# Will this change to a Trainium2 kernel pass its check?

The kernel runs 4 model parts in a row (deberta, vae, musicgen, opt350) on the 8 cores of one Trainium2 chip. It is written with Tile and Bass and kept as a source tree under src/, which a build step joins into one file. The check builds it, runs it in the instruction-level simulator with the race detector on, and compares the outputs with a reference. The source before the change passes.

## The change

~~~diff
--- a/src/deberta/mlp.py
+++ b/src/deberta/mlp.py
@@ -27,9 +27,10 @@
         mean, rs = self.stats.finish(EPS)
         self.t = self.buf("t")
         normalize_halves(self.env, self.z, mean, rs, [self.t[:, at] for at in HALVES])
-    def attention_output(self, mix, x):
+    def attention_output(self, mix, x, fill):
         terms = [(self.env.consts.ident[:], x[:], None), *((mix[:, r, :], self.w["wo"][:, r, :], None) for r in range(8))]
         self._product(terms, 0)
+        fill()
         self._normalize()
         self.x1t = self.buf("x1T")
         gained_transpose(self.env, self.t, 128, KD, self.cols["g_a"], self.cols["b_a"], self.x1t)
@@ -51,10 +52,11 @@
             return emit
         groups = [Group(products(f), gelus(f), nc.scalar) for f in range(0, KF, PER)]
         pipeline(env, "up", groups, [env.banks("m") for _ in range(4)], [w, x, self.hid, self.cols.t])
-    def down(self, fill):
+    def down(self, fill, then):
         terms = [(self.x1t[:, k, :], self.env.consts.ident[:], 128 * k) for k in range(KD)]
         terms += [(self.hid[:, k, :], self.w["down"][:, k, :], None) for k in range(KF)]
         self._product(terms, 1, fill)
+        then()
         self._normalize()
     def result(self, out, ready):
         env, nc = self.env, self.env.nc
--- a/src/schedule.py
+++ b/src/schedule.py
@@ -2,7 +2,7 @@
 from src.common.arena import Arena, Banks
 from src.common.consts import Consts, buffers
 from src.common.stream import Stream
-from src.common.weave import Filler
+from src.common.weave import PE, Filler
 from src.deberta import layer as deberta
 from src.deberta.plan import BUFFERS as DEBERTA
 from src.musicgen import layer as musicgen
@@ -47,20 +47,22 @@
     hold = env.stream.hold
     d.project()
     d.attend()
-    hold(d.mix_main[:])
+    hold(d.mix_rest[:])
     v.w.convs()
     v.w.projections()
     m.weights.outputs()
-    d.main.attention_output(d.mix_main, d.own_main)
+    rest = Filler(env.tc)
+    rest.add(d.rest.attention_output(d.mix_rest, d.own_rest))
+    d.main.attention_output(d.mix_main, d.own_main, lambda: rest.step(2, PE))
     v.prepare()
     d.main.up()
-    rest = Filler(env.tc)
-    rest.add(d.rest.attention_output(d.mix_rest, d.own_rest))
-    d.main.down(rest.step)
-    rest.drain()
+    def behind_down():
+        rest.drain()
+        rest.add(d.rest.mlp())
+        rest.step(1, PE)
+    d.main.down(rest.step, behind_down)
     v.w.turn()
     v.share_first(d.main.t, d.cols["g_m"], d.cols["b_m"])
-    rest.add(d.rest.mlp())
     d.main.result(v.xh[:, :, HALO : HALO + OWN], KC)
     rest.step(2)
     hold(v.got[:8])
~~~

## Review

The diff moves the first steps of the Filler named rest ahead of d.main.up() and changes the hold from d.mix_main to d.mix_rest in src/schedule.py. The question is how the schedule in src/schedule.py creates d, v and m, and what stands around the changed lines.

~~~text
$ cat -n src/schedule.py | sed -n '1,80p'
1	from concourse.bass import MemoryType
2	from src.common.arena import Arena, Banks
3	from src.common.consts import Consts, buffers
4	from src.common.stream import Stream
5	from src.common.weave import Filler
6	from src.deberta import layer as deberta
7	from src.deberta.plan import BUFFERS as DEBERTA
8	from src.musicgen import layer as musicgen
9	from src.musicgen.plan import BUFFERS as MUSICGEN
10	from src.opt350 import layer as opt350
11	from src.opt350.plan import BUFFERS as OPT350
12	from src.stages import STAGES
13	from src.vae import layer as vae
14	from src.vae.config import HALO, KC, OWN
15	from src.vae.plan import BUFFERS as VAE
16	SMALL_SLOTS = 4
17	ARENA_BYTES = 188 * 1024
18	ROLES = {
19	    "t": (0, 1, 2),
20	    "o": (2, 1, 1),
21	    "sb": (3, 1, 1),
22	    "sa": (4, 2, 2),
23	    "a": (2, 1, 2),
24	    "g": (2, 1, 1),
25	    "r": (3, 1, 1),
26	    "m": (4, 1, 4),
27	    "w": (4, 1, 4),
28	}
29	def run_all(env):
30	    tc = env.tc
31	    with (
32	        tc.tile_pool(name="small", bufs=SMALL_SLOTS) as small,
33	        tc.tile_pool(name="arena", bufs=1) as arena,
34	        tc.tile_pool(name="banks", bufs=1, space=MemoryType.PSUM) as banks,
35	        tc.manual_schedule(),
36	    ):
37	        env.small_pool = small
38	        env.arena = Arena(env, arena, [*buffers(STAGES[0], STAGES[-1]), *DEBERTA, *VAE, *MUSICGEN, *OPT350], STAGES, ARENA_BYTES)
39	        env.banks = Banks(banks, ROLES)
40	        stages(env)
41	def stages(env):
42	    d, v, m, o = deberta.Layer(env), vae.Layer(env), musicgen.Layer(env), opt350.Layer(env)
43	    env.stream = Stream(env)
44	    d.load_first()
45	    env.consts = Consts(env)
46	    env.consts.warm(env, 8)
47	    hold = env.stream.hold
48	    d.project()
49	    d.attend()
50	    hold(d.mix_main[:])
51	    v.w.convs()
52	    v.w.projections()
53	    m.weights.outputs()
54	    d.main.attention_output(d.mix_main, d.own_main)
55	    v.prepare()
56	    d.main.up()
57	    rest = Filler(env.tc)
58	    rest.add(d.rest.attention_output(d.mix_rest, d.own_rest))
59	    d.main.down(rest.step)
60	    rest.drain()
61	    v.w.turn()
62	    v.share_first(d.main.t, d.cols["g_m"], d.cols["b_m"])
63	    rest.add(d.rest.mlp())
64	    d.main.result(v.xh[:, :, HALO : HALO + OWN], KC)
65	    rest.step(2)
66	    hold(v.got[:8])
67	    m.weights.source()
68	    v.first(rest.step)
69	    rest.step(2)
70	    hold(v.got[:8])
71	    m.weights.projections()
72	    v.second(rest.step)
73	    rest.add(v.w.turn_keys(), first=True)
74	    rest.step(5)
75	    hold(v.all[:])
76	    m.weights.mlp()
77	    o.weights.early()
78	    y0_main = d.collect(d.main)
79	    v.attention(rest.step)
80	    m.take(v.odd_rows)
~~~

src/schedule.py lines 54 to 65 show the old order: rest.add comes after up(), drain after down(), mlp is added after share_first, and ROLES at lines 18 to 28 gives banks by role. The diff imports PE and Filler from src/common/weave.py. What do step, add, drain and PE do there?

~~~text
$ cat -n src/common/weave.py | sed -n '1,75p'
1	PE, ANY = "pe", "any"
2	class Filler:
3	    def __init__(self, tc):
4	        self.tc, self.queue, self.kind = tc, [], None
5	    def add(self, pieces, first=False):
6	        self.queue.insert(0 if first else len(self.queue), [pieces, next(pieces)])
7	    def step(self, n=1, kind=ANY):
8	        self.tc.no_sync_barrier()
9	        while n > 0 and self.queue and (kind == ANY or self.queue[0][1] == PE):
10	            n -= 1
11	            self.queue[0][1] = next(self.queue[0][0], None)
12	            if self.queue[0][1] is None:
13	                self.queue.pop(0)
14	        self.tc.no_sync_barrier()
15	    def drain(self):
16	        self.step(1 << 30)
~~~

src/common/weave.py lines 5 to 13 show that add runs the generator to its first yield at once, and that step with PE goes on only while the yielded kind at the queue head is PE. What do the deberta rest generators attention_output and mlp emit before and between their yields?

~~~text
$ cat -n src/deberta/rest.py | sed -n '1,80p'
1	from src.common.env import ACT, BF
2	from src.common.norms import ColumnNorm
3	from src.common.weave import ANY, PE
4	from src.deberta.config import D, EPS, KD, KF, OWN_REST
5	N = OWN_REST
6	def at(j):
7	    return slice(128 * j, 128 * (j + 1))
8	class Rest:
9	    def __init__(self, env, w, cols):
10	        self.env, self.w, self.cols, self.buf = env, w, cols, lambda n: env.arena(f"dr_{n}")
11	    def _evacuate(self, ps, z, bias):
12	        b = self.cols[bias].unsqueeze(2).to_broadcast([128, KD, N])
13	        self.env.nc.vector.tensor_add(out=z[:], in0=ps[:, : KD * N].rearrange("p (k t) -> p k t", k=KD), in1=b)
14	    def _norm(self, z, which, out):
15	        norm = ColumnNorm(self.env, z, KD, N, EPS, self.buf("c"), self.buf("w"))
16	        norm.cast()
17	        yield ANY
18	        norm.center()
19	        yield ANY
20	        norm.root(self.cols[f"g_{which}"])
21	        yield ANY
22	        norm.scale(self.cols[f"b_{which}"], out[:])
23	    def _product(self, ps, j, terms):
24	        for i, (lhs, rhs) in enumerate(terms):
25	            self.env.nc.tensor.matmul(ps[:, N * j : N * (j + 1)], lhsT=lhs, rhs=rhs, start=i == 0, stop=i == len(terms) - 1)
26	    def attention_output(self, mix, x):
27	        w, ident, ps = self.w["wo"], self.env.consts.ident, self.env.banks("m")
28	        for j in range(KD):
29	            if j % 2 == 0:
30	                yield PE
31	            self._product(ps, j, [(x[:N, at(j)], ident[:N, :N]), *((w[:, r, at(j)], mix[:, r, :]) for r in range(8))])
32	        yield ANY
33	        z, self.x1 = self.buf("z"), self.buf("x1T")
34	        self._evacuate(ps, z, "b_o")
35	        yield from self._norm(z, "a", self.x1)
36	    def mlp(self):
37	        env, nc, x1, hid = self.env, self.env.nc, self.x1, self.buf("hid")
38	        for f0 in range(0, KF, 4):
39	            yield PE
40	            ps = env.banks("m")
41	            for i in range(4):
42	                for k in range(KD):
43	                    nc.tensor.matmul(ps[:, N * i : N * (i + 1)], lhsT=self.w["up"][:, k, at(f0 + i)], rhs=x1[:, k, :], start=k == 0, stop=k == KD - 1)
44	            for i in range(4):
45	                f = f0 + i
46	                nc.scalar.activation(out=hid[:, f, :], in_=ps[:, N * i : N * (i + 1)], func=ACT.Gelu_apprx_tanh, bias=self.cols["b_up"][:, f : f + 1], scale=1.0)
47	        ps = env.banks("r")
48	        for j in range(KD):
49	            yield PE
50	            self._product(ps, j, [(env.consts.ident[:], x1[:, j, :]), *((self.w["down"][:, k, at(j)], hid[:, k, :]) for k in range(KF))])
51	        yield ANY
52	        z, yt = self.buf("z"), self.buf("yT")
53	        self._evacuate(ps, z, "b_down")
54	        yield from self._norm(z, "m", yt)
55	        yield ANY
56	        ps = env.banks("t", BF, D)
57	        for k in range(KD):
58	            nc.tensor.transpose(ps[:N, at(k)], yt[:, k, :], env.consts.ident[:])
59	        self.y = self.buf("y")
60	        nc.vector.tensor_copy(out=self.y[:N, :], in_=ps[:N, :])
~~~

src/deberta/rest.py lines 27 to 34 show one "m" tile made at add, written by the PE pieces and still to be read by _evacuate after the last PE piece; mlp lines 40 and 47 take "m" and "r". The diff's mlp.py hunk has up take four "m" banks in between. ROLES comes from src/schedule.py. How does Banks place them in src/common/arena.py?

~~~text
$ cat -n src/common/arena.py | sed -n '1,80p'
1	from concourse import mybir
2	from src.common.env import F32
3	ALIGN = 32
4	class Buf:
5	    def __init__(self, name, cols, dtype, first, last, bufs=1):
6	        self.name, self.cols, self.dtype, self.bufs = name, tuple(cols), dtype, bufs
7	        self.first, self.last = first, last
8	        n = mybir.dt.size(dtype)
9	        for c in self.cols:
10	            n *= c
11	        self.slot = -(-n // ALIGN) * ALIGN
12	        self.size = self.slot * bufs
13	def place(bufs, stages, limit):
14	    at = {s: i for i, s in enumerate(stages)}
15	    span = {b.name: (at[b.first], at[b.last]) for b in bufs}
16	    assert len(span) == len(bufs), "two buffers share a name"
17	    order = sorted(bufs, key=lambda b: (-(b.size * (1 + span[b.name][1] - span[b.name][0])), -b.size, b.name))
18	    placed, offsets = [], {}
19	    for b in order:
20	        lo, hi = span[b.name]
21	        busy = sorted((o, o + n) for o, n, l, h in placed if l <= hi and lo <= h)
22	        offset = 0
23	        for a, z in busy:
24	            if a - offset >= b.size:
25	                break
26	            offset = max(offset, z)
27	        assert offset + b.size <= limit, f"no room for {b.name}: {b.size} bytes from {offset}, limit {limit}"
28	        placed.append((offset, b.size, lo, hi))
29	        offsets[b.name] = offset
30	    return offsets
31	def peaks(bufs, stages):
32	    at = {s: i for i, s in enumerate(stages)}
33	    return {s: sum(b.size for b in bufs if at[b.first] <= i <= at[b.last]) for i, s in enumerate(stages)}
34	class Arena:
35	    def __init__(self, env, pool, bufs, stages, limit):
36	        self.pool, self.env = pool, env
37	        self.bufs = {b.name: b for b in bufs}
38	        self.offsets = place(bufs, stages, limit)
39	        self.top = max(self.offsets[b.name] + b.size for b in bufs)
40	    def __call__(self, name):
41	        b = self.bufs[name]
42	        return self.pool.tile([128, *b.cols], b.dtype, name=name, offset=self.offsets[name], bufs=b.bufs)
43	class Banks:
44	    BANK = 2048
45	    def __init__(self, pool, roles):
46	        self.pool, self.roles = pool, roles
47	    def __call__(self, role, dtype=F32, cols=None):
48	        first, width, slots = self.roles[role]
49	        cols = cols or width * self.BANK // mybir.dt.size(dtype)
50	        return self.pool.tile([128, cols], dtype, name=f"ps_{role}", tag=f"ps_{role}", offset=first * self.BANK, bufs=slots)
~~~

src/common/arena.py lines 47 to 50 show Banks give a tile by tag with first bank and slot count, so "m" takes four slots from bank 4, and "w", "sa" and "m" share them. Which banks do Main's _product, _normalize, up and down of the diff's mlp.py take, and through which pipeline?

~~~text
$ cat -n src/deberta/mlp.py | sed -n '1,75p'
1	from src.common.env import ACT, BF
2	from src.common.norms import RowStats, gained_transpose, normalize_halves
3	from src.common.pipeline import Group
4	from src.common.pipeline import run as pipeline
5	from src.deberta.config import D, EPS, KD, KF
6	HALVES = (slice(0, 384), slice(384, 768))
7	PER = 4
8	class Main:
9	    def __init__(self, env, w, cols, vectors):
10	        self.env, self.w, self.cols, self.vectors = env, w, cols, vectors
11	        self.buf = lambda name: env.arena("dm_" + name)
12	    def _product(self, terms, bias, fill=lambda n: None):
13	        nc, one = self.env.nc, self.env.consts.row
14	        self.z, self.stats = [], RowStats(self.env, 128, 2)
15	        for h, at in enumerate(HALVES):
16	            ps = self.env.banks("a")
17	            nc.tensor.matmul(ps[:, :384], lhsT=one[0:1, :], rhs=self.vectors[0:1, bias, at], start=True, stop=False)
18	            mine = [t for t in terms if t[2] is None or at.start <= t[2] < at.stop]
19	            for i, (lhs, rhs, col) in enumerate(mine):
20	                out = ps[:, :384] if col is None else ps[:, col - at.start : col - at.start + 128]
21	                nc.tensor.matmul(out, lhsT=lhs, rhs=rhs if col is not None else rhs[:, at], start=False, stop=i == len(mine) - 1)
22	                if i % 6 == 2:
23	                    fill(1)
24	            self.z.append(ps[:, :384])
25	            self.stats.add(h, ps[:, :384])
26	    def _normalize(self):
27	        mean, rs = self.stats.finish(EPS)
28	        self.t = self.buf("t")
29	        normalize_halves(self.env, self.z, mean, rs, [self.t[:, at] for at in HALVES])
30	    def attention_output(self, mix, x):
31	        terms = [(self.env.consts.ident[:], x[:], None), *((mix[:, r, :], self.w["wo"][:, r, :], None) for r in range(8))]
32	        self._product(terms, 0)
33	        self._normalize()
34	        self.x1t = self.buf("x1T")
35	        gained_transpose(self.env, self.t, 128, KD, self.cols["g_a"], self.cols["b_a"], self.x1t)
36	    def up(self):
37	        env, w, nc = self.env, self.w["up"], self.env.nc
38	        self.hid, bias, x = self.buf("hid"), self.cols["b_up"], self.x1t
39	        def products(f0):
40	            def emit(ps):
41	                for i in range(PER):
42	                    for k in range(KD):
43	                        last = nc.tensor.matmul(ps[:, i * 128 : (i + 1) * 128], lhsT=w[:, k, 128 * (f0 + i) : 128 * (f0 + i + 1)], rhs=x[:, k, :], start=k == 0, stop=k == KD - 1)
44	                return last
45	            return emit
46	        def gelus(f0):
47	            def emit(ps):
48	                for i in range(PER):
49	                    last = nc.scalar.activation(out=self.hid[:, f0 + i, :], in_=ps[:, i * 128 : (i + 1) * 128], func=ACT.Gelu_apprx_tanh, bias=bias[:, f0 + i : f0 + i + 1], scale=1.0)
50	                return last
51	            return emit
52	        groups = [Group(products(f), gelus(f), nc.scalar) for f in range(0, KF, PER)]
53	        pipeline(env, "up", groups, [env.banks("m") for _ in range(4)], [w, x, self.hid, self.cols.t])
54	    def down(self, fill):
55	        terms = [(self.x1t[:, k, :], self.env.consts.ident[:], 128 * k) for k in range(KD)]
56	        terms += [(self.hid[:, k, :], self.w["down"][:, k, :], None) for k in range(KF)]
57	        self._product(terms, 1, fill)
58	        self._normalize()
59	    def result(self, out, ready):
60	        env, nc = self.env, self.env.nc
61	        gained_transpose(env, self.t[:, 128 * ready :], 128, KD - ready, self.cols["g_m"][:, ready:], self.cols["b_m"][:, ready:], out[:, ready:])
62	        ps = env.banks("t", BF, D)
63	        for k in range(KD):
64	            nc.tensor.transpose(ps[:, 128 * k : 128 * (k + 1)], out[:, k, :], env.consts.ident[:])
65	        self.y = self.buf("y")
66	        nc.scalar.copy(out=self.y[:], in_=ps[:])
~~~

src/deberta/mlp.py line 53 takes four "m" tiles before the pipeline starts; down's fill at line 23 is where rest goes on. Hazard A: ps of rest plus up's four tiles want five slots of four. Hazard B: t, x1 and z buffers, or the "a" and "r" banks, reused early. How does src/common/pipeline.py, imported at line 4, wait for and release the banks?

~~~text
$ cat -n src/common/pipeline.py | sed -n '1,80p'
1	from src.common.counters import Counter, done
2	class Group:
3	    def __init__(self, products, evacuate, engine):
4	        self.products, self.evacuate, self.engine = products, evacuate, engine
5	def run(env, name, groups, banks, tiles):
6	    nc, made = env.nc, Counter(env.tc, name + "_made")
7	    engines = list({id(g.engine): g.engine for g in groups}.values())
8	    out = {id(e): Counter(env.tc, f"{name}_out{i}") for i, e in enumerate(engines)}
9	    freed, keys = [], {}
10	    with env.tc.tile_critical(name=name, done=keys):
11	        for i, g in enumerate(groups):
12	            ps = banks[i % len(banks)]
13	            if i >= len(banks):
14	                counter, n = freed[i - len(banks)]
15	                counter.wait(nc.tensor, n)
16	            made.mark(g.products(ps))
17	            made.wait(g.engine, i + 1)
18	            counter = out[id(g.engine)]
19	            freed.append((counter, counter.mark(g.evacuate(ps))))
20	        keys.update(done([made, *out.values()], [*banks, *tiles]))
~~~

src/common/pipeline.py lines 10 to 20 run up inside one tile_critical, with all four banks in its done keys, and the waits written in these lines are on counters that the call itself makes. How Tile itself makes a fifth tile of a tag wait was not shown by those lines. Where does the library's Tile, used for tile_pool in src/schedule.py, treat slots, release and deadlock?

~~~text
$ grep -rnE '[Dd]eadlock|def tile\(|release.*(slot|tile)|slot.*(release|wait)' lib/concourse
(library or docs, not printed)
~~~

The grep pointed to lib/concourse/tile_rust.pyi lines 111 and 220 for the tile call, and to tile_scheduler.py lines 129 to 146 for the raising of DeadlockException, whose text gets the slot waits added if that string is not empty. Hazard A turns on the slot rule. When does a tile whose tag has all its slots taken wait, and on what does the release follow?

~~~text
$ cat -n lib/concourse/tile_rust.pyi | sed -n '85,160p'
(library or docs, not printed)
~~~

Hazard A asks whether "m" or overlapping roles are taken between the first rest pieces and up, since v.prepare and attention_output lie there by the diff's schedule.py hunk. Where does src call env.banks, and which roles can stand between?

~~~text
$ grep -rnE 'banks\(' src
src/opt350/layer.py:32:        nc, ps = self.env.nc, self.env.banks("a")
src/opt350/layer.py:39:        first, ps = ps is None, self.env.banks("a") if ps is None else ps
src/opt350/layer.py:77:        ps = env.banks("t", BF, D)
src/opt350/attention.py:8:        ps = env.banks("t", BF, 8 * S)
src/opt350/attention.py:29:    ps = env.banks("m")
src/opt350/attention.py:36:    s = env.banks("a")
src/opt350/attention.py:48:    tp = env.banks("a")
src/opt350/attention.py:52:    o = env.banks("m")
src/opt350/attention.py:57:    pl = env.banks("a")
src/deberta/mlp.py:16:            ps = self.env.banks("a")
src/deberta/mlp.py:53:        pipeline(env, "up", groups, [env.banks("m") for _ in range(4)], [w, x, self.hid, self.cols.t])
src/deberta/mlp.py:62:        ps = env.banks("t", BF, D)
src/deberta/project.py:6:    ps = env.banks("t", BF, D)
src/deberta/project.py:11:    ps = env.banks("m")
src/deberta/project.py:62:        ps = self.env.banks("m")
src/deberta/rest.py:27:        w, ident, ps = self.w["wo"], self.env.consts.ident, self.env.banks("m")
src/deberta/rest.py:40:            ps = env.banks("m")
src/deberta/rest.py:47:        ps = env.banks("r")
src/deberta/rest.py:56:        ps = env.banks("t", BF, D)
src/deberta/attention.py:15:        self.wide, self.narrow = [env.banks("sa"), env.banks("sa")], env.banks("sb")
src/deberta/attention.py:16:        self.early, self.late, self.acc = env.banks("t", BF), env.banks("t", BF), env.banks("o")
src/musicgen/layer.py:60:        banks = [env.banks("a") for _ in HALVES]
src/musicgen/layer.py:98:        self.hid, sums = self.buf("hid"), env.banks("g")
src/musicgen/layer.py:112:        pipeline(env, "m_up", groups, [env.banks("m"), env.banks("m")], [self.w["up"], ht, self.hid])
src/vae/layer.py:37:        ps = env.banks("t", BF, 4 * KC)
src/vae/layer.py:101:        ps = env.banks("t", BF, C)
src/vae/layer.py:107:        ps = env.banks("t", BF, C)
src/vae/groups.py:25:        ps = env.banks("g")
src/vae/groups.py:38:        ps = env.banks("g")
src/vae/conv.py:3:    banks = [env.banks("m") for _ in range(KC)]
src/vae/attention.py:27:        ps = env.banks("t", BF, C)
src/vae/attention.py:39:        ps = env.banks("m")
src/vae/attention.py:51:    nc, ident, pt, o = env.nc, env.consts.ident, env.arena("v_pT"), env.banks("g")
src/vae/attention.py:53:        ps = env.banks("t", BF, 512)
src/vae/attention.py:66:        ps = env.banks("t", BF, 256)
src/vae/weights.py:25:            ps = env.banks("t", BF, C)
src/common/products.py:4:    ps = env.banks("t", BF, n * rows)
src/common/products.py:10:    ps = ps if ps is not None else env.banks("m")[:, :n]
src/common/products.py:15:    ps = ps if ps is not None else env.banks("m")[:n, : cols.stop - cols.start]
src/common/products.py:20:    ps = env.banks("m")[:, :cols]
(49 lines in all)
~~~

The stub at tile_rust.pyi gave signatures and no slot rule. The grep over src shows rest.py line 27 and mlp.py line 53 as takers of "m" in this stretch. The slot rule decides hazard A. What do the documents say of a tile that finds the slots of its tag taken, and of the cycle that results?

~~~text
$ grep -rnE '[Dd]eadlock|bufs.*(wait|slot|release|reuse)|(slot|rotat).*(wait|release|last)' docs
(library or docs, not printed)
~~~

The grep pointed to 02-tile.md line 206, which says, of the written order in a manual_schedule region, that the compile ends in a deadlock where a slot is needed that nothing but a later instruction of the same engine frees; line 33 gives slot sharing within a tag, and line 48 treats tiles placed by offset. How many PE pieces remain after two steps, and how many groups up has, turn on which values of KD, KF, D and N?

~~~text
$ grep -rnE '\b(KD|KF|D|OWN_REST|N|F)\b.*=' src/deberta/config.py
1:T, D, E, FF = 1280, 768, 64, 3072
2:KD, KF, RT = D // 128, FF // 128, T // 128
6:OWN_MAIN, OWN_REST = 128, 32
~~~

src/deberta/config.py lines 1 and 2 give D=768, FF=3072, so KD is 6 and KF is 24: rest has three PE pieces and up six groups over four banks. Two pieces leave j=4 and j=5 for down. By 02-tile.md, found at lines 33 and 48, which accesses free a tagged slot, and when does the next taker wait?

~~~text
$ cat -n docs/trainium-docs/programming-models/02-tile.md | sed -n '28,64p'
(library or docs, not printed)
~~~

The lines read answer it: by 02-tile.md line 48, on tiles placed with offset=, the first write to a tile waits for the last use of any tile whose writes to those bytes came before. Five "m" tiles overlap in time over four slots, and the slot of rest is freed only after later PE work. Does the check on the changed kernel end in the cycle of waits that these lines make?

## Verdict

1. The change moves rest.add and two PE steps ahead of d.main.up(). add runs next() (src/common/weave.py lines 5-6), which makes the "m" tile ps of src/deberta/rest.py line 27, and the two steps write it, so it is taken before up.
2. KD is 768 // 128 = 6 (src/deberta/config.py lines 1-2). The generator yields PE at j = 0, 2 and 4, so two steps write j = 0 to 3 and stop at j = 4. The products j = 4 and 5, then _evacuate (line 34), come in d.main.down's fill.
3. Before the change ps was taken after up, in program order behind all of up's groups.
4. Role "m" has four slots (src/schedule.py line 26). up takes four "m" tiles (src/deberta/mlp.py line 53), and KF = 24 with PER = 4 gives six groups, so src/common/pipeline.py lines 11-16 write all four inside one critical section. 1 + 4 = 5 tiles on 4 slots: one of up's tiles must lie on the bank of ps.
5. Its first write waits for the last use of ps (02-tile.md line 48). That use is the evacuation, which needs PE products written after up. PE stays in up: a cycle like that of line 206, except that the evacuation that frees the slot is on the Vector engine (src/deberta/rest.py line 13) and waits for the later PE products.
6. Open: hold on d.mix_rest, the early mlp piece before Main's _normalize (its "m" bank and dr_hid writes), and arena reuse. Their deciding lines were not read; they weigh less, since the cycle likely stops the build first.

Forecast: deadlock.

## The check

~~~text
tile_stack_deberta_vae_musicgen_opt350.py: 39 modules, 1942 lines
E   concourse.bass_interp.DeadlockException: Deadlock detected!
E   Tile ps_m_1413 (needed by I-9021, InstRemoteWaitInc from src/common/pipeline.py:10) is waiting for a slot of tag 'ps_m' (without tag= or offset=, a tile's tag is its name) of pool 'banks' (bufs=4); all of that tag's slots are held by ps_m_1307, ps_m_1410, ps_m_1411, ps_m_1412.
E   If the tiles on a line above must be live at the same time, raise bufs= for their tag or give some of them another tag.
E   If tiles on the same bytes must be live at the same time, give one of them other bytes, for example with offset= or a larger ring window.
Core 0 deadlocked waiting for tile slot ps_m_1413 (space=PSUM, bytes=262144, tag=Some("ps_m_banks_101")) in I-9021
(cores stuck: [0]; every core's waits and its program are in check.log)
1 failed
~~~

## Finding the cause

The check stopped at the build: ps_m_1413 finds the ps_m slots held by ps_m_1307 and 1410 to 1412, and the instruction comes from pipeline.py line 10, the critical section of up. In which stages does src/deberta/plan.py, named in src/schedule.py line 7, hold the dr_ and dm_ buffers?

~~~text
$ grep -rnE . src/deberta/plan.py
1:from src.common.arena import Buf
2:from src.common.env import BF, F32
3:from src.deberta.config import D, KD, KF, OWN_MAIN, OWN_REST, RT, T
4:from src.deberta.inputs import WA, WB, WR
5:BUFFERS = [
6:    Buf("d_x", (2, D), BF, "d_in", "d_in", 6),
7:    Buf("d_xT", (KD, T), BF, "d_in", "d_att"),
8:    *(Buf(f"d_w{n}", (KD, 192), BF, "d_in", "d_in") for n in "kv"),
9:    Buf("d_wq", (KD, 192), BF, "d_in", "d_att"),
10:    Buf("d_vec1", (128,), BF, "d_in", "d_in"),
11:    Buf("d_vec1T", (2,), F32, "d_in", "d_in"),
12:    Buf("d_bv", (128,), BF, "d_in", "d_in"),
13:    Buf("d_qtmp", (512,), F32, "d_in", "d_in", 2),
14:    Buf("d_neg", (1,), F32, "d_in", "d_att"),
15:    Buf("d_pick", (2,), F32, "d_in", "d_att"),
16:    Buf("d_kT", (T,), BF, "d_in", "d_att"),
17:    Buf("d_qa", (T,), BF, "d_in", "d_att"),
18:    Buf("d_qb", (640,), BF, "d_in", "d_att"),
19:    Buf("d_v", (RT, 2, 65), BF, "d_in", "d_att"),
20:    *(Buf(f"d_bias_{n}", (w,), BF, "d_in", "d_att") for n, w in (("a", WA), ("b", WB), ("r", WR))),
21:    Buf("d_s", (T,), F32, "d_att", "d_att", 2),
22:    Buf("d_p", (T,), BF, "d_att", "d_att", 2),
23:    Buf("d_pT", (T,), BF, "d_att", "d_att", 2),
24:    Buf("d_low", (2,), F32, "d_att", "d_att", 2),
25:    Buf("d_inv", (4,), F32, "d_att", "d_att"),
26:    Buf("d_mixn", (4, 64), BF, "d_att", "d_att", 2),
27:    Buf("d_send", (8, OWN_MAIN), BF, "d_att", "d_att"),
28:    Buf("d_send_rest", (8, OWN_REST), BF, "d_att", "d_att"),
29:    Buf("d_mix", (8, OWN_MAIN), BF, "d_att", "d_mlp"),
30:    Buf("d_mix_rest", (8, OWN_REST), BF, "d_att", "d_mlp"),
31:    Buf("d_own", (D,), BF, "d_in", "d_mlp"),
32:    Buf("d_own_rest", (D,), BF, "d_in", "d_mlp"),
33:    Buf("d_wo", (8, D), BF, "d_in", "d_mlp"),
34:    Buf("d_up", (KD, KF * 128), BF, "d_in", "v2"),
35:    Buf("d_down", (KF, D), BF, "d_in", "v3"),
36:    Buf("d_vec2", (128,), BF, "d_in", "d_att"),
37:    Buf("d_vec2T", (60,), F32, "d_att", "v3"),
38:    Buf("d_rows", (2, D), BF, "d_in", "d_mlp"),
39:    Buf("dm_t", (D,), BF, "d_mlp", "v1"),
40:    Buf("dm_x1T", (KD, OWN_MAIN), BF, "d_mlp", "d_mlp"),
(46 lines in all)
~~~

The message named ps_m_1307 first among the holders, likely the tile of rest. Which tiles and lines do the log's entries for ps_m_1307, ps_m_1410 and ps_m_1413 name, and does another tag wait beside them?

~~~text
$ grep -rnE 'ps_m_1307|ps_m_141[0-3]|waiting for (a slot|tile slot|bytes)' check.log
65944:Core 0 deadlocked waiting for tile slot ps_m_1413 (space=PSUM, bytes=262144, tag=Some("ps_m_banks_101")) in instruction I-9021
71912:I-1416:  PE Matmult out=[sym_ap(ps_m_1410)] in=[sym_ap(dm_x1T_1381), sym_ap(d_up_495)] start_tensor_calc=True stop_tensor_calc=False tile_size=(128, 128) tile_position=(0, 0)  layer=timed_kernel
71913:I-1417:  PE Matmult no_sync_deps=[I-1416] out=[sym_ap(ps_m_1410)] in=[sym_ap(dm_x1T_1381), sym_ap(d_up_495)] start_tensor_calc=False stop_tensor_calc=False tile_size=(128, 128) tile_position=(0, 0)  layer=timed_kernel
71914:I-1418:  PE Matmult no_sync_deps=[I-1417] out=[sym_ap(ps_m_1410)] in=[sym_ap(dm_x1T_1381), sym_ap(d_up_495)] start_tensor_calc=False stop_tensor_calc=False tile_size=(128, 128) tile_position=(0, 0)  layer=timed_kernel
71915:I-1419:  PE Matmult no_sync_deps=[I-1418] out=[sym_ap(ps_m_1410)] in=[sym_ap(dm_x1T_1381), sym_ap(d_up_495)] start_tensor_calc=False stop_tensor_calc=False tile_size=(128, 128) tile_position=(0, 0)  layer=timed_kernel
71916:I-1420:  PE Matmult no_sync_deps=[I-1419] out=[sym_ap(ps_m_1410)] in=[sym_ap(dm_x1T_1381), sym_ap(d_up_495)] start_tensor_calc=False stop_tensor_calc=False tile_size=(128, 128) tile_position=(0, 0)  layer=timed_kernel
71917:I-1421:  PE Matmult no_sync_deps=[I-1420] out=[sym_ap(ps_m_1410)] in=[sym_ap(dm_x1T_1381), sym_ap(d_up_495)] start_tensor_calc=False stop_tensor_calc=True tile_size=(128, 128) tile_position=(0, 0)  layer=timed_kernel
71918:I-1422:  PE Matmult no_sync_deps=[I-1421] out=[sym_ap(ps_m_1410)] in=[sym_ap(dm_x1T_1381), sym_ap(d_up_495)] start_tensor_calc=True stop_tensor_calc=False tile_size=(128, 128) tile_position=(0, 0)  layer=timed_kernel
71919:I-1423:  PE Matmult no_sync_deps=[I-1422] out=[sym_ap(ps_m_1410)] in=[sym_ap(dm_x1T_1381), sym_ap(d_up_495)] start_tensor_calc=False stop_tensor_calc=False tile_size=(128, 128) tile_position=(0, 0)  layer=timed_kernel
71920:I-1424:  PE Matmult no_sync_deps=[I-1423] out=[sym_ap(ps_m_1410)] in=[sym_ap(dm_x1T_1381), sym_ap(d_up_495)] start_tensor_calc=False stop_tensor_calc=False tile_size=(128, 128) tile_position=(0, 0)  layer=timed_kernel
71921:I-1425:  PE Matmult no_sync_deps=[I-1424] out=[sym_ap(ps_m_1410)] in=[sym_ap(dm_x1T_1381), sym_ap(d_up_495)] start_tensor_calc=False stop_tensor_calc=False tile_size=(128, 128) tile_position=(0, 0)  layer=timed_kernel
71922:I-1426:  PE Matmult no_sync_deps=[I-1425] out=[sym_ap(ps_m_1410)] in=[sym_ap(dm_x1T_1381), sym_ap(d_up_495)] start_tensor_calc=False stop_tensor_calc=False tile_size=(128, 128) tile_position=(0, 0)  layer=timed_kernel
71923:I-1427:  PE Matmult no_sync_deps=[I-1426] out=[sym_ap(ps_m_1410)] in=[sym_ap(dm_x1T_1381), sym_ap(d_up_495)] start_tensor_calc=False stop_tensor_calc=True tile_size=(128, 128) tile_position=(0, 0)  layer=timed_kernel
[cut]
~~~

The stages that plan.py gives are counted by the list STAGES that src/schedule.py line 12 imports. What order of stages does src/stages.py give, against which the early steps of rest can be set?

~~~text
$ grep -rnE . src/stages.py
1:STAGES = ("d_in", "d_att", "d_mlp", "v1", "v2", "v3", "m1", "m2", "m3", "o1", "o2")
~~~

Stages run d_in, d_att, d_mlp, v1 and on, by stages.py line 1, and dm_x1T ends at d_mlp by plan.py line 40; the log shows I-9021 waiting for the slot of ps_m_1413, and up's matmuls on ps_m_1410. Lines 41 to 46 of plan.py were not shown. Which stages do the dr_ buffers have?

~~~text
$ grep -rnE 'Buf\(f?"d[mr]_' src/deberta/plan.py
39:    Buf("dm_t", (D,), BF, "d_mlp", "v1"),
40:    Buf("dm_x1T", (KD, OWN_MAIN), BF, "d_mlp", "d_mlp"),
41:    Buf("dm_hid", (KF, OWN_MAIN), BF, "d_mlp", "d_mlp"),
42:    Buf("dm_y", (D,), BF, "v1", "v3"),
43:    *(Buf(f"dr_{n}", (KD, OWN_REST), t, "d_mlp", "v3") for n, t in (("z", F32), ("c", F32), ("w", BF), ("x1T", BF), ("yT", BF))),
44:    Buf("dr_hid", (KF, OWN_REST), BF, "v1", "v3"),
45:    Buf("dr_y", (D,), BF, "v2", "m1"),
~~~

The cause turns on whether ps_m_1307 is the tile of rest with products left after up. The log lines shown so far listed only other tiles for it. Which instructions write or read ps_m_1307, under which numbers, and is the reader on another engine?

~~~text
$ grep -rnE '\(ps_m_1307\)' check.log
(nothing)
~~~

The pattern for ps_m_1307 with its closing bracket matched nothing, so this look showed none of its accesses; by number 1307 precedes dm_x1T_1381, which the log printed. dr_hid begins at v1 by plan.py line 44. Before up is reduced to three banks, what does v.prepare, standing between, take or emit in src/vae/layer.py?

~~~text
$ grep -rnE 'def |ones|banks|transpose|self\.env\.arena|buf\(' src/vae/layer.py
4:from src.common.norms import gained_transpose
6:from src.vae.attention import attend, queries, transposed_product, turn_rows, weights
12:    def __init__(self, env):
15:    def prepare(self):
22:    def _share(self, x, n, slot=0):
23:        out = self.env.arena(f"v_out{n}")
26:    def share_first(self, t, gain, bias):
32:        gained_transpose(env, t, OWN, KC, gain, bias, self.own)
35:    def _halo(self):
37:        ps = env.banks("t", BF, 4 * KC)
39:            nc.tensor.transpose(ps[:, 4 * k : 4 * (k + 1)], self.edges[0:4, 128 * k : 128 * (k + 1)], env.consts.ident[:4, :4])
45:    def first(self, fill):
60:    def second(self, fill):
72:        def evacuate(o, ps):
81:    def attention(self, fill):
98:        transposed_product(env, self.w.w["o"], mt, lambda o, ps: nc.vector.scalar_tensor_tensor(out=self.y3[:, o, :], in0=ps, scalar=c["b_o"][:, o : o + 1], in1=self.x2[:, o, :], op0=ALU.add, op1=ALU.add))
99:    def odd_rows(self, out):
101:        ps = env.banks("t", BF, C)
103:            env.nc.tensor.transpose(ps[0:64, 128 * k : 128 * (k + 1)], self.y3[:, k, 1::2], env.consts.ident[:])
105:    def all_rows(self):
106:        env, self.out = self.env, self.env.arena("v_y")
107:        ps = env.banks("t", BF, C)
109:            env.nc.tensor.transpose(ps[:, 128 * k : 128 * (k + 1)], self.y3[:, k, :], env.consts.ident[:])
111:    def collect(self):
~~~

The earlier list of bank takers was cut at 40 of 49 lines, and overlap with banks 4 to 7 matters for ps of rest, which lives until down. Which lines in src/common take banks by role, including through a variable or through gained_transpose?

~~~text
$ grep -rnE 'banks\(|def gained_transpose' src/common
src/common/products.py:4:    ps = env.banks("t", BF, n * rows)
src/common/products.py:10:    ps = ps if ps is not None else env.banks("m")[:, :n]
src/common/products.py:15:    ps = ps if ps is not None else env.banks("m")[:n, : cols.stop - cols.start]
src/common/products.py:20:    ps = env.banks("m")[:, :cols]
src/common/stream.py:42:        ps = env.banks("t", BF, 128)
src/common/consts.py:37:        ps = env.banks("w")
src/common/heads.py:12:        lo, ps = slice(E * h, E * (h + 1)), env.banks("m")
src/common/heads.py:24:    tp = env.banks("t", BF, 256)
src/common/heads.py:28:    o = env.banks("m")
src/common/norms.py:27:def gained_transpose(env, t, rows, tiles, gain, bias, out, times=1):
src/common/norms.py:30:    parts = [(env.banks("t", BF, n * rows), lo, n) for lo, n in ((0, cut), (cut, tiles - cut))]
src/common/norms.py:52:        ps = env.banks("m")[:, :n]
src/common/norms.py:63:        ps = env.banks("m")[:n, 0:1]
src/common/norms.py:73:        ps = env.banks("m")[:, :n]
~~~

src/common/norms.py line 30 takes two "t" tiles in gained_transpose, as many as that role has slots, and lines 52, 63 and 73 take "m". The grep of vae/layer.py named no bank in prepare at line 15. What small tiles and "m" banks does ColumnNorm hold between its steps, with RowStats still open around the moved drain?

~~~text
$ cat -n src/common/norms.py | sed -n '1,80p'
1	from src.common.env import ACT, ALU, BF, F32
2	def rsqrt(env, v, cols, out=None):
3	    half = env.consts.half[: v.shape[0], :].to_broadcast([v.shape[0], cols])
4	    env.nc.gpsimd.tensor_tensor(out=v if out is None else out, in0=v, in1=half, op=ALU.pow)
5	    return v if out is None else out
6	class RowStats:
7	    def __init__(self, env, rows, parts):
8	        self.env, self.rows = env, rows
9	        self.st = env.small((parts, 6), F32, "ln_st")
10	    def add(self, i, x):
11	        self.env.nc.vector.bn_stats(out=self.st[: self.rows, i, :], in_=x)
12	    def finish(self, eps):
13	        env, n = self.env, self.rows
14	        mv = env.small((2,), F32, "ln_mv")
15	        env.nc.vector.bn_aggr(out=mv[:n, :], in_=self.st[:n, :, :])
16	        v = env.small((1,), F32, "ln_v")
17	        env.nc.vector.tensor_scalar_add(v[:n, :], mv[:n, 1:2], eps)
18	        return mv[:n, 0:1], rsqrt(env, v[:n, :], 1)
19	def normalize(env, x, mean, rs, out):
20	    env.nc.vector.tensor_scalar(out=out, in0=x, scalar1=mean, scalar2=rs, op0=ALU.subtract, op1=ALU.mult)
21	def normalize_halves(env, halves, mean, rs, outs):
22	    rows = mean.shape[0]
23	    shift = env.small((1,), F32, "ln_shift")[:rows]
24	    env.nc.vector.scalar_tensor_tensor(out=shift, in0=mean, scalar=-1.0, in1=rs, op0=ALU.mult, op1=ALU.mult)
25	    normalize(env, halves[0], mean, rs, outs[0])
26	    env.nc.scalar.activation(out=outs[1], in_=halves[1], func=ACT.Identity, bias=shift, scale=rs)
27	def gained_transpose(env, t, rows, tiles, gain, bias, out, times=1):
28	    nc = env.nc
29	    cut = (3 * tiles + 4) // 5 if times == 1 else tiles // 2
30	    parts = [(env.banks("t", BF, n * rows), lo, n) for lo, n in ((0, cut), (cut, tiles - cut))]
31	    for ps, lo, n in parts:
32	        for k in range(n):
33	            nc.tensor.transpose(ps[:, k * rows : (k + 1) * rows], t[:rows, 128 * (lo + k) : 128 * (lo + k + 1)], env.consts.ident[:rows, :rows])
34	    for part, (ps, lo, n) in enumerate(parts):
35	        for rep in range(times):
36	            for k in range(n):
37	                i = tiles * rep + lo + k
38	                src, g, b = ps[:, k * rows : (k + 1) * rows], gain[:, i : i + 1], bias[:, i : i + 1]
39	                if part:
40	                    nc.scalar.activation(out=out[:, i, :], in_=src, func=ACT.Identity, bias=b, scale=g)
41	                else:
42	                    nc.vector.tensor_scalar(out=out[:, i, :], in0=src, scalar1=g, scalar2=b, op0=ALU.mult, op1=ALU.add)
43	class ColumnNorm:
44	    def __init__(self, env, x, tiles, n, eps, c, w):
45	        self.env, self.x, self.tiles, self.n, self.eps, self.c, self.w = env, x, tiles, n, eps, c, w
46	    def _spread(self, v):
47	        return v.unsqueeze(1).to_broadcast([128, self.tiles, self.n])
48	    def cast(self):
49	        self.env.nc.scalar.copy(out=self.w[:], in_=self.x[:])
50	    def center(self):
51	        env, nc, n = self.env, self.env.nc, self.n
52	        ps = env.banks("m")[:, :n]
53	        for k in range(self.tiles):
54	            nc.tensor.matmul(ps, lhsT=env.consts.ones[:], rhs=self.w[:, k, :], start=k == 0, stop=k == self.tiles - 1)
55	        mean = env.small((n,), F32, "cn_mean")
56	        nc.vector.tensor_scalar_mul(mean[:], ps, 1.0 / (128 * self.tiles))
57	        nc.vector.tensor_tensor(out=self.c[:], in0=self.x[:], in1=self._spread(mean[:]), op=ALU.subtract)
58	        nc.vector.tensor_mul(out=self.w[:], in0=self.c[:], in1=self.c[:])
59	    def _each(self, v):
60	        return v.unsqueeze(2).to_broadcast([128, self.tiles, self.n])
61	    def root(self, gain):
62	        env, nc, n = self.env, self.env.nc, self.n
63	        ps = env.banks("m")[:n, 0:1]
64	        for k in range(self.tiles):
65	            nc.tensor.matmul(ps, lhsT=self.w[:, k, :], rhs=env.consts.ones[:, 0:1], start=k == 0, stop=k == self.tiles - 1)
66	        v, self.diag = env.small((1,), F32, "cn_v")[:n], env.small((n,), F32, "cn_diag")[:n]
67	        nc.vector.tensor_scalar(out=v, in0=ps, scalar1=1.0 / (128 * self.tiles), scalar2=self.eps, op0=ALU.mult, op1=ALU.add)
68	        rsqrt(env, v, 1)
69	        nc.vector.tensor_mul(out=self.c[:], in0=self.c[:], in1=self._each(gain))
70	        nc.vector.tensor_scalar_mul(self.diag, env.consts.identf[:n, :n], v)
71	    def scale(self, bias, out):
72	        env, nc, n = self.env, self.env.nc, self.n
73	        ps = env.banks("m")[:, :n]
74	        nc.tensor.matmul(ps, lhsT=env.consts.onesf[:n, :], rhs=self.diag, start=True, stop=True)
75	        nc.vector.tensor_mul(out=self.c[:], in0=self.c[:], in1=self._spread(ps))
76	        nc.vector.tensor_add(out=out, in0=self.c[:], in1=self._each(bias))
77	    def run(self, gain, bias, out):
78	        self.cast()
79	        self.center()
80	        self.root(gain)
~~~

The grep named no bank in lines 15 to 21 of src/vae/layer.py, but prepare may call other code, and with the tile of rest open it stands ahead of up. What do prepare and its neighbours emit, and on which engine or bank?

~~~text
$ cat -n src/vae/layer.py | sed -n '10,36p'
10	from src.vae.weights import Weights
11	class Layer:
12	    def __init__(self, env):
13	        self.env = env
14	        self.w = Weights(env)
15	    def prepare(self):
16	        env = self.env
17	        self.groups = Groups(env)
18	        self.edges, self.got = env.arena("v_edges"), env.arena("v_got1")
19	        env.nc.gpsimd.memset(self.edges[0:4, :], 0.0)
20	        self.x = Exchange(env, [self.got[:8], self.edges[0:4, :]], sems=2)
21	        self.ends = (env.consts.col(LEFT_OK), env.consts.col(RIGHT_OK))
22	    def _share(self, x, n, slot=0):
23	        out = self.env.arena(f"v_out{n}")
24	        self.groups.moments(x, out)
25	        self.x.gather(self.got[:8], out[:8, :], slot)
26	    def share_first(self, t, gain, bias):
27	        env = self.env
28	        self.gain, self.bias = gain, bias
29	        self.xh = env.arena("v_xh")
30	        self.own = self.xh[:, 0:KC, HALO : HALO + OWN]
31	        self.x.neighbours(self.edges[0:4, :], t[0:2, 0:C], t[OWN - 2 : OWN, 0:C], 1)
32	        gained_transpose(env, t, OWN, KC, gain, bias, self.own)
33	        self._share(self.own, 1)
34	        self.x.close()
35	    def _halo(self):
36	        env, nc = self.env, self.env.nc
~~~

ColumnNorm takes one "m" bank each in center, root and scale, at norms.py lines 52, 63 and 73, and none in cast, and RowStats uses differently named small tiles; Exchange sits at vae/layer.py line 20 and prepare shows no bank there. Pipeline takes banks modulo their number at pipeline.py line 12. Does the kernel pass when up takes three banks, beside the one of rest?

The message names the slots of tag ps_m: ps_m_1413 waits for one, held by ps_m_1307, ps_m_1410, ps_m_1411 and ps_m_1412, of bufs=4 (src/schedule.py line 26). ps_m_1410 to 1413 are likely the four tiles of src/deberta/mlp.py's up, whose matmuls the log shows on 1410; ps_m_1307 is likely the tile of src/deberta/rest.py line 27. The change sets it off by adding rest and stepping two PE pieces in the fill of attention_output, ahead of up. Products j = 4 and 5 and _evacuate at line 34 remain for down's fill, behind up in program order, so the slot cannot come free while PE stands in up's critical section. 1 + 4 = 5 tiles need five slots, and there are four.

~~~diff
--- a/src/deberta/mlp.py
+++ b/src/deberta/mlp.py
@@ -51,7 +51,7 @@
                 return last
             return emit
         groups = [Group(products(f), gelus(f), nc.scalar) for f in range(0, KF, PER)]
-        pipeline(env, "up", groups, [env.banks("m") for _ in range(4)], [w, x, self.hid, self.cols.t])
+        pipeline(env, "up", groups, [env.banks("m") for _ in range(3)], [w, x, self.hid, self.cols.t])
     def down(self, fill, then):
         terms = [(self.x1t[:, k, :], self.env.consts.ident[:], 128 * k) for k in range(KD)]
         terms += [(self.hid[:, k, :], self.w["down"][:, k, :], None) for k in range(KF)]
~~~

The build likely gets past up, as three tiles of up and one of rest fill exactly four slots, and the six groups rotate over three banks by freed counts. The early pieces of rest stay where the change put them. The check likely passes; the moved mlp piece and its dr_hid bytes are the remaining doubt.

~~~text
tile_stack_deberta_vae_musicgen_opt350.py: 39 modules, 1942 lines
Relative error of output 0 in the simulator: 3.900e-03
Relative error of output 1 in the simulator: 4.738e-03
Relative error of output 2 in the simulator: 5.710e-03
Relative error of output 3 in the simulator: 1.147e-02
1 passed
~~~

## Why

The change calls rest.add and two PE steps before d.main.up(). The "m" tile of src/deberta/rest.py line 27 is then taken ahead of up, while its last products and _evacuate are left for the fill of down. up in src/deberta/mlp.py took four more "m" tiles, and role "m" has four slots (src/schedule.py line 26). Tile's scheduler stopped the build: ps_m_1413 waited for a slot while ps_m_1307 and ps_m_1410 to 1412 held all four. No printed line names ps_m_1307 as the tile of rest; that is inferred. With up cut to three "m" tiles and nothing else altered, the check passed.

In these versions, the build held where the "m" tiles of up plus any "m" tile of rest left unfinished across up came to four (4+0, then 3+1), and failed at five (4+1).

Read before the verdict: src/schedule.py:1-80, src/common/weave.py:1-75, src/deberta/rest.py:1-80, src/common/arena.py:1-80, src/deberta/mlp.py:1-75, src/common/pipeline.py:1-80, lib/concourse/tile_rust.pyi:85-160, docs/trainium-docs/programming-models/02-tile.md:28-64.
